# Will this change to a Trainium2 kernel pass its check?

The kernel runs 3 model parts in a row (tinyllama, hgrn, minicpm2) on the 8 cores of one Trainium2 chip. It is written with Tile and Bass and kept as a source tree under src/, which a build step joins into one file. The check builds it, runs it in the instruction-level simulator with the race detector on, and compares the outputs with a reference. The source before the change passes.

## The change

~~~diff
--- a/src/common/stream.py
+++ b/src/common/stream.py
@@ -51,6 +51,8 @@
                 return tile[:, k, :]
             k -= tile.shape[1]
         raise IndexError((name, k))
+def by_columns(w, width=512):
+    return [(at, w[:, at : at + width]) for at in range(0, w.shape[1], width)]
 def by_ktiles(count, columns, chunk, parts):
     def piece(k, n):
         def fill(ins, t):
--- a/src/hgrn/plan.py
+++ b/src/hgrn/plan.py
@@ -1,7 +1,7 @@
 from src.common import vectors
 from src.common.chunks import A, B, BODY, TAIL
 from src.common.ctx import ALU, BF16, F32
-from src.common.stream import Load, by_ktiles
+from src.common.stream import Load, by_columns, by_ktiles
 from src.hgrn.config import KT
 BUFFERS = [
     ("half_bias", 8, "in", "gatesB"), ("ones_row", 256, "in", "mix"),
@@ -23,7 +23,8 @@
         src = ins[name]
         whole = src.rearrange("(c r) n -> r c n", r=192)
         pairs = src.rearrange("(j h r) n -> h r j n", h=2, r=192)
-        return [(t[:, 0:8], whole[0:128]), (t[0:64, 8:12], pairs[0, 128:192]), (t[64:128, 8:12], pairs[1, 128:192])]
+        ends = [(t[0:64, 8:12], pairs[0, 128:192]), (t[64:128, 8:12], pairs[1, 128:192])]
+        return [(t[:, c : c + 2], whole[0:128, c : c + 2]) for c in range(0, 8, 2)] + ends
     return [([128, KT, 256], fill)]
 _gate_up = by_ktiles(KT, 1024, 1, lambda ins: [(0, ins["hgrn_w_mgate"]), (512, ins["hgrn_w_mup"])])
 LOADS = [
@@ -31,7 +32,7 @@
     Load("wp2", "proj", "mix", rows_192("hgrn_w_o_own")),
     Load("wgu2", "downA", "proj3", _gate_up[:7]),
     Load("wgu2_rest", "downB", "proj3", _gate_up[7:]),
-    Load("wd2", "downB", "up3", by_ktiles(4, 1536, 1, lambda ins: [(0, ins["hgrn_w_mdown"])])),
+    Load("wd2", "downB", "up3", by_ktiles(4, 1536, 1, lambda ins: by_columns(ins["hgrn_w_mdown"]))),
 ]
 def finish_gates(cx, piece):
     t = cx.stream.arrived["wg2"][piece]
--- a/src/minicpm2/plan.py
+++ b/src/minicpm2/plan.py
@@ -24,14 +24,15 @@
 def past(cx, name, b, k):
     return cx.stream.arrived[name][b // STEP][:, b % STEP, k * 64 : k * 64 + 64]
 def _down(ins, t):
-    return [(t[:], ins["minicpm2_w_down"].rearrange("(k p) n -> p k n", p=120))]
+    w = ins["minicpm2_w_down"].rearrange("(k p) n -> p k n", p=120)
+    return [(t[:, k, at : at + 512], w[:, k, at : at + 512]) for k in range(4) for at in range(0, 1536, 512)]
 LOADS = [
     Load("k_past", "tail", "qkv3", _past("minicpm2_k_past")),
     Load("wq3", "tail", "qkv3", by_ktiles(KT, 320, 4, lambda ins: [(at, ins["minicpm2_w_" + x]) for at, x in ((0, "q"), (192, "k"), (256, "v"))])),
-    Load("v_past", "qkv3", "mix", _past("minicpm2_v_past")),
-    Load("wp3", "qkv3", "proj3", rows_192("minicpm2_w_o_own")),
+    Load("v_past", "tail", "mix", _past("minicpm2_v_past")),
+    Load("wp3", "tail", "proj3", rows_192("minicpm2_w_o_own")),
     Load("wgu3", "scores", "up3", by_ktiles(KT, 960, 1, lambda ins: [(0, ins["minicpm2_w_gate"]), (480, ins["minicpm2_w_up"])])),
-    Load("wd3", "up3", "up3", [([120, 4, 1536], _down)]),
+    Load("wd3", "mix", "up3", [([120, 4, 1536], _down)]),
 ]
 EXCHANGES = {
     "m": [("m_full", "", [128, 8, SEQS], BF16), ("m_half", "", [128, 9, SEQS], BF16)],
--- a/src/schedule.py
+++ b/src/schedule.py
@@ -116,27 +116,26 @@
     go(up, project2.run(cx, B, B, 5), sent, mlp2.down(cx, A, (2, 3, 4)))
     few, scale, turning = mlp2.few(cx, TAIL, (0, 1)), mlp2.row(cx, B), cache.turn(cx, (0, 1, 2, 3))
     cx.stream.hold(some(few, 1))
-    cx.stream.feed("wq3", "k_past")
+    cx.stream.feed("wq3", "k_past", "v_past", "wp3")
     go(few)
     some(scale, 1)
     go(mlp2.up(cx, B, (4, 5), scale), finish2.reduce(cx, TAIL, TAIL, 6), turning)
 def minicpm2(cx):
     asking, scored, mixed = qkv3.run(cx), scores.run(cx), mix.run(cx)
     cx.stream.hold(some(asking, 1))
-    cx.stream.feed("v_past", "wp3")
     go(project2.run(cx, BODY, C, 6), asking)
+    cx.stream.feed("wgu3")
     some(scored, 1)
-    cx.stream.feed("wgu3")
-    go(mlp2.down(cx, B, (4, 5, 6)), scored, mixed)
+    go(mlp2.down(cx, B, (4, 5, 6)), scored)
+    cx.stream.feed("wd3")
+    go(mixed)
     scale = mlp2.row(cx, BODY)
     some(scale, 1)
     go(mlp2.up(cx, BODY, (2, 3), scale))
     go(project3.run(cx), mlp2.down(cx, BODY, (4, 5, 6)))
     go(finish2.reduce(cx, A, A, 1), finish2.reduce(cx, B, B, 2))
     raised = mlp3.up(cx)
-    cx.stream.hold(some(raised, 1))
-    cx.stream.feed("wd3")
-    some(raised, 11)
+    some(raised, 12)
     finish2.turn(cx, A, 1)
     finish2.turn(cx, B, 3)
     go(raised, mlp3.down(cx), finish2.reduce(cx, BODY, BODY, 2))
--- a/src/tinyllama/plan.py
+++ b/src/tinyllama/plan.py
@@ -1,6 +1,6 @@
 from src.common.chunks import ALL
 from src.common.ctx import BF16, F32
-from src.common.stream import Load, by_ktiles
+from src.common.stream import Load, by_columns, by_ktiles
 from src.tinyllama.config import HIDDEN, KT, TT
 BUFFERS = [
     ("junk", 4096, "in", "attn"), ("h1", 12288, "in", "attn"),
@@ -24,10 +24,10 @@
 def _kv_piece(ins, t):
     return [(t[:, i], ins["tinyllama_w_" + x].rearrange("(p kt) n -> p kt n", kt=KT)) for i, x in enumerate("kv")]
 def _down_last(ins, t):
-    return [(t[0:64, 0], ins["tinyllama_w_down"][640:704])]
+    return [(t[0:64, 0, at : at + 512], part) for at, part in by_columns(ins["tinyllama_w_down"][640:704])]
 def _pad(nc, t):
     nc.vector.memset(t[64:128, 0], 0.0)
-_down = by_ktiles(5, 2048, 1, lambda ins: [(0, ins["tinyllama_w_down"][0:640])])
+_down = by_ktiles(5, 2048, 1, lambda ins: by_columns(ins["tinyllama_w_down"][0:640]))
 def _x_piece(tile):
     def fill(ins, t):
         return [(t[:], ins["tinyllama_x"][tile * 128 : tile * 128 + 128])]
~~~

## Review

The diff adds by_columns to src/common/stream.py and moves the loads v_past, wp3, wgu3 and wd3 to earlier places. This look opens src/common/stream.py around that hunk: how does a Load pick its memory, what does feed issue, and what do hold and the phase names in a Load mean?

~~~text
$ cat -n src/common/stream.py | sed -n '1,75p'
1	from concourse import mybir
2	from src.common.ctx import BF16
3	RING = 6
4	class Load:
5	    def __init__(self, name, first, last, pieces, aside=False):
6	        self.name, self.first, self.last, self.pieces, self.aside = name, first, last, pieces, aside
7	    def buffers(self):
8	        out = []
9	        for i, (shape, *_) in enumerate(self.pieces):
10	            size = 2
11	            for n in shape[1:]:
12	                size *= n
13	            out.append((f"{self.name}.{i}", size, self.first, self.last))
14	        return out
15	class Stream:
16	    def __init__(self, cx, loads):
17	        self.cx, self.turn, self.gate, self.depth = cx, 0, None, RING
18	        self.loads = {load.name: load for load in loads}
19	        self.arrived = {load.name: [] for load in loads}
20	        self.ring = [cx.tc.alloc_semaphore(f"weights{i}") for i in range(RING)]
21	    def feed(self, *names, count=None):
22	        for name in names:
23	            todo = self.loads[name].pieces[len(self.arrived[name]) :]
24	            for shape, fill, *prepare in todo[:count]:
25	                self._start(name, shape, fill, *prepare)
26	    def hold(self, instruction):
27	        self.gate = instruction
28	    def _start(self, name, shape, fill, prepare=None):
29	        cx, aside = self.cx, self.loads[name].aside
30	        if aside:
31	            semaphore, queue = cx.tc.alloc_semaphore(f"aside {name}{len(self.arrived[name])}"), cx.nc.scalar
32	        else:
33	            semaphore, queue = self.ring[self.turn % self.depth], cx.nc.sync
34	            self.turn += 1
35	        tile = cx.tile(f"{name}.{len(self.arrived[name])}", shape, BF16)
36	        parts = fill(cx.ins, tile)
37	        if prepare is not None:
38	            prepare(cx.nc, tile)
39	        with cx.tc.tile_critical(name="load", done={(semaphore, 16 * len(parts)): [tile]}):
40	            section = cx.tc.active_crit_inst
41	            for dst, src in parts:
42	                queue.dma_start(out=dst, in_=src).then_inc(semaphore, 16)
43	        if self.gate is not None and not aside:
44	            how = mybir.DependencyInfo(mybir.DependencyClass.Sync, mybir.DependencyReason.DATA)
45	            cx.tc.add_manual_dep(section, self.gate.ins.name, how, reason="weights held for an exchange")
46	            self.gate = None
47	        self.arrived[name].append(tile)
48	    def ktile(self, name, k, *more):
49	        for tile in [tile for load in (name, *more) for tile in self.arrived[load]]:
50	            if k < tile.shape[1]:
51	                return tile[:, k, :]
52	            k -= tile.shape[1]
53	        raise IndexError((name, k))
54	def by_ktiles(count, columns, chunk, parts):
55	    def piece(k, n):
56	        def fill(ins, t):
57	            out = []
58	            for at, src in parts(ins):
59	                src = src.rearrange("(kt p) n -> p kt n", p=128)[:, k : k + n]
60	                out.append((t[:, :, at : at + src.shape[2]], src))
61	            return out
62	        return [128, n, columns], fill
63	    return [piece(k, min(chunk, count - k)) for k in range(0, count, chunk)]
~~~

Each piece of a load that is not aside takes one of the ring semaphores by turn and issues its parts on nc.sync; an aside piece gets a semaphore of its own and nc.scalar. Either expects 16 per part; hold gates the next piece that is not aside. Memory comes from cx.tile and the phase names, not shown here. Following cx.tile, buffers and the phase names of the diff: where are the phases ordered and the tiles placed?

~~~text
$ grep -rnE 'def tile\(|buffers\(\)|BUFFERS|"up3"|"scores"|"qkv3"|RING|\.depth|Arena|alloc_semaphore|def release|def place' src
src/minicpm2/plan.py:5:BUFFERS = [
src/minicpm2/plan.py:6:    ("kT3", PAIRS * 642 * 2, "tail", "scores"),
src/minicpm2/plan.py:7:    ("h3", KT * 24 * 2, "qkv3", "qkv3"), ("flat3", 1280, "qkv3", "qkv3"), ("angles3", 128, "proj2", "qkv3"),
src/minicpm2/plan.py:8:    ("rot3", 1024, "qkv3", "qkv3", 3), ("turned3", 512, "qkv3", "qkv3"), ("new_v", 128, "proj2", "mix"),
src/minicpm2/plan.py:9:    ("qz", 1880, "proj2", "scores"), ("own3", 48, "proj2", "mix"), ("spread3", 48, "mix", "mix"),
src/minicpm2/plan.py:10:    ("p3", 1284, "scores", "mix"), ("pT3", 720, "mix", "mix"), ("p_new", 144, "proj2", "mix"),
src/minicpm2/plan.py:12:    ("m_full", 384, "qkv3", "proj3"), ("m_half", 448, "qkv3", "proj3"),
src/minicpm2/plan.py:13:    ("xn3", 192, "proj3", "proj3"), ("sq3", 96, "proj3", "proj3"), ("x4", 100, "proj2", "fin3"), ("x4_all", 832, "qkv3", "fin3"),
src/minicpm2/plan.py:14:    ("h4", KT * 24 * 2, "up3", "up3"), ("side3", 960, "up3", "up3"), ("hid3", 960, "up3", "up3"), ("hidT3", 192, "up3", "up3"),
src/minicpm2/plan.py:15:    ("part3", 768, "up3", "fin3"), ("y2", 768, "fin3", "fin3"), ("recv3", 6144, "qkv3", "fin3"), ("landing", 12288, "qkv3", "fin3"), ("y1_own", 1536, "mix", "fin3"),
src/minicpm2/plan.py:29:    Load("k_past", "tail", "qkv3", _past("minicpm2_k_past")),
src/minicpm2/plan.py:30:    Load("wq3", "tail", "qkv3", by_ktiles(KT, 320, 4, lambda ins: [(at, ins["minicpm2_w_" + x]) for at, x in ((0, "q"), (192, "k"), (256, "v"))])),
src/minicpm2/plan.py:31:    Load("v_past", "qkv3", "mix", _past("minicpm2_v_past")),
src/minicpm2/plan.py:32:    Load("wp3", "qkv3", "proj3", rows_192("minicpm2_w_o_own")),
src/minicpm2/plan.py:33:    Load("wgu3", "scores", "up3", by_ktiles(KT, 960, 1, lambda ins: [(0, ins["minicpm2_w_gate"]), (480, ins["minicpm2_w_up"])])),
src/minicpm2/plan.py:34:    Load("wd3", "up3", "up3", [([120, 4, 1536], _down)]),
src/schedule.py:12:BUFFERS = consts.BUFFERS + p1.BUFFERS + p2.BUFFERS + p3.BUFFERS + [b for load in LOADS for b in load.buffers()]
src/schedule.py:25:    places = arena.solve(BUFFERS)
src/schedule.py:50:    cx.stream.depth = 3
src/common/ctx.py:11:    def tile(self, name, shape, dtype, chunk=""):
src/common/stream.py:3:RING = 6
src/common/stream.py:17:        self.cx, self.turn, self.gate, self.depth = cx, 0, None, RING
src/common/stream.py:20:        self.ring = [cx.tc.alloc_semaphore(f"weights{i}") for i in range(RING)]
src/common/stream.py:31:            semaphore, queue = cx.tc.alloc_semaphore(f"aside {name}{len(self.arrived[name])}"), cx.nc.scalar
src/common/stream.py:33:            semaphore, queue = self.ring[self.turn % self.depth], cx.nc.sync
src/common/consts.py:4:BUFFERS = [
src/common/consts.py:21:    ("sq", 512, "proj", "qkv3", 3),
src/common/timeline.py:10:    "qkv3", "scores", "mix", "proj3",
src/common/timeline.py:11:    "up3", "fin3",
src/common/pipeline.py:25:        cx.live[name] = cx.tc.alloc_semaphore(name.replace(" ", "_"))
src/tinyllama/plan.py:5:BUFFERS = [
src/tinyllama/plan.py:15:    ("y0", 512, "upC", "qkv3", 3), ("y0_rows", 4096, "gatesA", "tail", 2),
src/build.py:181:    def place(name):
src/hgrn/plan.py:6:BUFFERS = [
src/hgrn/plan.py:14:    ("xn2", 1024, "gatesA", "up3", 4), ("xg2", 512, "gatesA", "mix", 4), ("xg2_allA", 4096, "upA", "tail"), ("xg2_allB", 4096, "upA", "scores"),
src/hgrn/plan.py:15:    ("xg2_allT", 768, "upA", "tail"), ("xg2_allD", 3328, "qkv3", "proj3"),
src/hgrn/plan.py:16:    ("row4", 512, "gatesB", "proj3", 4), ("hid2", 1024, "gatesB", "up3", 4),
src/hgrn/plan.py:17:    ("part2", 4096, "tail", "up3", 3), ("part2T", 768, "tail", "up3"),
src/hgrn/plan.py:18:    ("recv2A", 4096, "upA", "up3"), ("recv2T", 768, "upA", "qkv3"), ("recv2B", 4096, "qkv3", "up3"), ("recv2D", 3328, "qkv3", "up3"),
src/hgrn/plan.py:19:    ("y1", 1536, "proj2", "fin3"), ("x3", 100, "proj2", "up3"), ("x3_all", 832, "upA", "qkv3"),
(41 lines in all)
~~~

The matches point to src/schedule.py: line 12 gathers the buffers, line 25 solves the places with arena, and line 50 sets the stream's depth to 3. The phase lists are in src/common/timeline.py. This look follows those lines: where does depth change?

~~~text
$ cat -n src/schedule.py | sed -n '1,80p'
1	from concourse import bass, mybir
2	from src.common import arena, consts, matmul, vectors
3	from src.common.chunks import A, ALL, B, BODY, C, TAIL
4	from src.common.ctx import BF16, F32, Ctx
5	from src.common.exchange import Exchange
6	from src.common.stream import Stream
7	from src.common.weave import run as go, some
8	from src.tinyllama import plan as p1, inputs, qkv as qkv1, attention, project as project1, mlp as mlp1, finish as finish1
9	from src.hgrn import plan as p2, gates, scan, project as project2, mlp as mlp2, finish as finish2
10	from src.minicpm2 import plan as p3, cache, qkv as qkv3, scores, mix, project as project3, mlp as mlp3, finish as finish3
11	LOADS = vectors.LOADS + p1.LOADS + p2.LOADS + p3.LOADS
12	BUFFERS = consts.BUFFERS + p1.BUFFERS + p2.BUFFERS + p3.BUFFERS + [b for load in LOADS for b in load.buffers()]
13	EXCHANGES = p1.EXCHANGES | p2.EXCHANGES | p3.EXCHANGES
14	GROUPS = (
15	    ("mixA", "mixB", "xg1A", "xg1 sums A", "mixC", "xg1B", "xg1 sums B", "xg1C", "xg1 sums C"),
16	    (
17	        "part1A", "y0A", "y0 sums A", "part1B", "part1C", "y0B", "y0 sums B", "zA", "y0C", "y0 sums C", "zB", "xg2A",
18	        "xg2 sums A", "zT", "xg2T", "xg2 sums T", "xg2B", "xg2 sums B", "zD", "part2A", "part2T", "x3",
19	    ),
20	    ("xg2D", "xg2 sums D", "part2B", "m", "x4", "part2D", "y2"),
21	)
22	UP, DOWN = (6, 0, 1, 2), (3, 4, 5)
23	ORDERED = {getattr(mybir.EngineType, e) for e in ("PE", "Activation", "DVE", "Pool", "SP")}
24	def run(tc, ins, outs):
25	    places = arena.solve(BUFFERS)
26	    with tc.tile_pool(name="arena", bufs=1) as sbuf, tc.psum_pool(name="banks", bufs=1) as psum:
27	        cx = Ctx(tc, dict(ins), outs, sbuf, psum, places)
28	        owned = bass.ds((cx.pid % 6) * 256, 256)
29	        for name in ("hgrn_w_o", "minicpm2_w_o"):
30	            cx.ins[name + "_own"] = cx.ins[name][:, owned]
31	        for name in vectors.OWNED:
32	            cx.ins[name + "_own"] = cx.ins[name][owned]
33	        cx.ins["tinyllama_x_own"] = cx.ins["tinyllama_x"][:, bass.ds(cx.pid * 256, 256)]
34	        cx.stream = Stream(cx, LOADS)
35	        with tc.manual_schedule(engines=ORDERED):
36	            start(cx)
37	            tinyllama(cx)
38	            hgrn(cx)
39	            minicpm2(cx)
40	            cx.exchange.finish()
41	def start(cx):
42	    consts.warm(cx)
43	    consts.identity(cx, "ident", BF16)
44	    consts.identity(cx, "ident32", F32)
45	    inputs.load(cx)
46	    cx.stream.feed("vec_rows", "wo1")
47	    cx.stream.feed("wgu1", count=4)
48	    cx.stream.feed("x_own", "own_rows", "bias_o")
49	    cx.stream.feed("wgu1", count=3)
50	    cx.stream.depth = 3
51	    cx.exchange = Exchange(cx, [[(name, EXCHANGES[name]) for name in group] for group in GROUPS])
52	def tinyllama(cx):
53	    consts.build(cx)
54	    qkv1.prepare(cx)
55	    matmul.keep_warm(cx, 7168, 4)
56	    woven = attention.run(cx)
57	    some(woven, 1)
58	    vectors.turn(cx)
59	    gates.prepare(cx)
60	    a, b, c = (project1.run(cx, chunk, n) for n, chunk in enumerate(ALL))
61	    cx.stream.hold(some(a, 1))
62	    cx.stream.feed("wgu1", count=2)
63	    go(a, woven)
64	    some(b, 3)
65	    up, scale = mlp1.up_by_rows(cx, A, (3, 4, 5)), mlp1.row(cx, A)
66	    cx.stream.hold(some(up, 1))
67	    cx.stream.feed("wgu1", "wd1", "wg2", "wp2")
68	    go(b)
69	    some(up, 6)
70	    some(scale, 1)
71	    some(up, 3)
72	    go(scale)
73	    scale = mlp1.row(cx, B)
74	    some(up, 2)
75	    some(scale, 1)
76	    some(up, 2)
77	    go(scale, up)
78	    up, scale = mlp1.up(cx, B, UP), mlp1.row(cx, C)
79	    some(up, 1)
80	    some(c, 3)
~~~

The same matches show cx.tile defined at src/common/ctx.py:11, with the phase names behind it in src/common/timeline.py and the solver in arena. This look goes on from src/schedule.py:81 through the rest of that file: in which order do feed, hold and the generators run around the hunks?

~~~text
$ cat -n src/schedule.py | sed -n '81,150p'
81	    some(up, 1)
82	    go(c, up)
83	    cx.stream.feed("wgu2")
84	    go(mlp1.down(cx, A, DOWN))
85	    some(scale, 1)
86	    up, summed = mlp1.up(cx, C, UP, scale), finish1.reduce(cx, A, 3)
87	    for unit in range(3):
88	        last = some(up, 1)
89	        p2.finish_gates(cx, 2 * unit)
90	        p2.finish_gates(cx, 2 * unit + 1)
91	    cx.stream.hold(last)
92	    go(summed)
93	def hgrn(cx):
94	    cx.stream.feed("wgu2_rest", "wd2")
95	    go(mlp1.down(cx, B, DOWN), mlp1.down(cx, C, DOWN))
96	    gated, summed = gates.run(cx, A, (6, 0, 1, 2, 4)), finish1.reduce(cx, B, 5)
97	    some(gated, 2)
98	    some(summed, 1)
99	    go(gated, summed, scan.run(cx, A, [A]))
100	    stored = finish1.store(cx, A, (3, 5))
101	    some(stored, 2)
102	    go(finish1.reduce(cx, C, 3))
103	    go(gates.run(cx, B, (6, 0, 1, 2, 4)), scan.run(cx, B, [B]))
104	    a, sent, up = project2.run(cx, A, A, 3), scan.run(cx, C, [TAIL, BODY]), mlp2.up(cx, A, (3, 4), mlp2.row(cx, A))
105	    some(a, 2)
106	    gated = gates.run(cx, C, (5, 6, 0, 1, 2))
107	    some(gated, 2)
108	    go(a, gated)
109	    some(sent, 1)
110	    qkv3.prepare(cx)
111	    go(stored, finish1.store(cx, B, (3, 5)))
112	    stored = finish1.store(cx, C, (5, 6))
113	    some(stored, 2)
114	    some(up, 2)
115	    go(project2.run(cx, TAIL, C, 6), stored)
116	    go(up, project2.run(cx, B, B, 5), sent, mlp2.down(cx, A, (2, 3, 4)))
117	    few, scale, turning = mlp2.few(cx, TAIL, (0, 1)), mlp2.row(cx, B), cache.turn(cx, (0, 1, 2, 3))
118	    cx.stream.hold(some(few, 1))
119	    cx.stream.feed("wq3", "k_past")
120	    go(few)
121	    some(scale, 1)
122	    go(mlp2.up(cx, B, (4, 5), scale), finish2.reduce(cx, TAIL, TAIL, 6), turning)
123	def minicpm2(cx):
124	    asking, scored, mixed = qkv3.run(cx), scores.run(cx), mix.run(cx)
125	    cx.stream.hold(some(asking, 1))
126	    cx.stream.feed("v_past", "wp3")
127	    go(project2.run(cx, BODY, C, 6), asking)
128	    some(scored, 1)
129	    cx.stream.feed("wgu3")
130	    go(mlp2.down(cx, B, (4, 5, 6)), scored, mixed)
131	    scale = mlp2.row(cx, BODY)
132	    some(scale, 1)
133	    go(mlp2.up(cx, BODY, (2, 3), scale))
134	    go(project3.run(cx), mlp2.down(cx, BODY, (4, 5, 6)))
135	    go(finish2.reduce(cx, A, A, 1), finish2.reduce(cx, B, B, 2))
136	    raised = mlp3.up(cx)
137	    cx.stream.hold(some(raised, 1))
138	    cx.stream.feed("wd3")
139	    some(raised, 11)
140	    finish2.turn(cx, A, 1)
141	    finish2.turn(cx, B, 3)
142	    go(raised, mlp3.down(cx), finish2.reduce(cx, BODY, BODY, 2))
143	    finish2.turn(cx, C, 3)
144	    go(finish3.run(cx))
~~~

Depth falls to 3 at line 50, so from then on the loads share three semaphores. wd3 loses its hold (lines 137-138), and the hold of line 125 now reaches wgu3, with v_past and wp3 moved up to line 119. Following arena.solve: which rules let two tiles share bytes?

~~~text
$ grep -rnE '^.+$' src/common/arena.py
1:import random
2:from src.common.timeline import STAGE
3:LIMIT = 207 * 1024
4:ALIGN = 32
5:TRIES = 4000
6:def solve(buffers):
7:    rows = []
8:    for name, size, first, last, *slots in buffers:
9:        step, slots = -(-size // ALIGN) * ALIGN, slots[0] if slots else 1
10:        rows.append((step * slots, name, STAGE[first], STAGE[last], step, slots))
11:    assert len({r[1] for r in rows}) == len(rows), "two buffers share a name"
12:    tops = []
13:    for seed in range(TRIES):
14:        shuffle = random.Random(seed)
15:        weight = {r[1]: r[0] * (r[3] - r[2] + 2) * shuffle.uniform(0.4, 1.0) for r in rows}
16:        places, top = _place(sorted(rows, key=lambda r: (-weight[r[1]], r[1])))
17:        if top <= LIMIT:
18:            return places
19:        tops.append(top)
20:    raise AssertionError(f"no room: {min(tops)}; needed by stage {_needed(rows)}")
21:def _place(rows):
22:    placed, places = [], {}
23:    for total, name, first, last, step, slots in rows:
24:        at = 0
25:        for low, high in sorted((o, o + t) for o, t, f, l in placed if f <= last and first <= l):
26:            if at + total <= low:
27:                break
28:            at = max(at, high)
29:        placed.append((at, total, first, last))
30:        places[name] = (at, step, slots)
31:    return places, max(o + t for o, t, _, _ in placed)
32:def _needed(rows):
33:    return {stage: sum(r[0] for r in rows if r[2] <= n <= r[3]) for stage, n in STAGE.items()}
~~~

arena.solve shares bytes only between buffers whose stage intervals are disjoint (lines 23-28), and raises when 4000 tries exceed 207 KiB. So stage order and the wait of a new tile decide two hazards: overwriting a live tile, and lack of room. Following STAGE in src/common/timeline.py, what is the whole stage order?

~~~text
$ grep -rnE '^.+$' src/common/timeline.py
1:NAMES = (
2:    "in", "attn",
3:    "proj",
4:    "upA", "upB", "downA", "upC",
5:    "downB",
6:    "gatesA",
7:    "gatesB",
8:    "proj2",
9:    "tail",
10:    "qkv3", "scores", "mix", "proj3",
11:    "up3", "fin3",
12:)
13:STAGE = {name: n for n, name in enumerate(NAMES)}
14:FIRST, LAST = NAMES[0], NAMES[-1]
~~~

timeline.py gives tail, qkv3, scores, mix, proj3, up3, fin3 in a row, so buffers ending at gatesB or proj2 may still lie under v_past and wp3, those ending at scores under wd3; those ending at tail may no longer lie under the first two, nor those ending at mix or proj3 under wd3. Following cx.tile from stream.py:35 to src/common/ctx.py:11: how does a tile that takes old bytes get tied to the readers of the earlier tile?

~~~text
$ cat -n src/common/ctx.py | sed -n '1,50p'
1	from concourse import mybir
2	BF16, F32, I32 = mybir.dt.bfloat16, mybir.dt.float32, mybir.dt.int32
3	ALU, ACT = mybir.AluOpType, mybir.ActivationFunctionType
4	BANK = 2048
5	class Ctx:
6	    def __init__(self, tc, ins, outs, sbuf, psum, places):
7	        self.tc, self.nc, self.ins, self.outs = tc, tc.nc, ins, outs
8	        self.sbuf, self.psum, self.places = sbuf, psum, places
9	        self.live, self.turns = {}, {}
10	        self.pid = self.nc.sync.partition_id()
11	    def tile(self, name, shape, dtype, chunk=""):
12	        place = name + chunk if name + chunk in self.places else name
13	        offset, step, slots = self.places[place]
14	        turn = self.turns.get(place, 0)
15	        self.turns[place] = turn + 1
16	        size = 2 if dtype == BF16 else 4
17	        for n in shape[1:]:
18	            size *= n
19	        assert size <= step, f"{name}: {size} bytes in a buffer of {step}"
20	        t = self.sbuf.tile(list(shape), dtype, offset=offset + (turn % slots) * step, name=f"{name}{turn}")
21	        self.live[name + chunk] = t
22	        return t
23	    def __getitem__(self, name):
24	        return self.live[name]
25	    def bank(self, shape, dtype, ring):
26	        turn = self.turns.get(ring, 0)
27	        self.turns[ring] = turn + 1
28	        return self.psum.tile(list(shape), dtype, offset=ring[turn % len(ring)] * BANK, name=f"bank{ring[turn % len(ring)]}")
~~~

ctx.tile passes a fixed offset to the Tile pool (line 20), so the waits for old readers are Tile's own, likely by emission order. The diff also raises 16 * len(parts) per semaphore (stream.py:39). Following tile_critical and done from that line into the library: how are done counts accumulated and kept apart between loads on one semaphore?

~~~text
$ grep -rnE 'def tile_critical|max_sem|MAX_SEM|sem.*(65535|32767|4095|1023|255)|[Ss]emaphore.*(max|limit|overflow|exceed|wrap)|done: *dict|in done\b|done\.items|outstanding' lib/concourse
(library or docs, not printed)
~~~

Those lines did not show how counts accumulate; they point to tile_critical at lib/concourse/tile_rust.pyi:849 with done at line 854. This look follows that pointer: do the documented semantics say whether a second section on a semaphore waits for the first, and whether increments of a later load can meet an earlier wait?

~~~text
$ cat -n lib/concourse/tile_rust.pyi | sed -n '845,924p'
(library or docs, not printed)
~~~

The stub at lines 849-855 gives the signature of tile_critical alone, so the semantics of done stay open. Following the same argument, done, into docs/: what do the pages say of several sections on one semaphore and of the order in which queue transfers complete?

~~~text
$ grep -rnE 'tile_critical|done=|done\b.*semaphore|semaphore.*done\b|manual_schedule|semaphore.*(value|maximum|limit|bits)|same queue|in-flight|DMA ring|descriptors?.*(limit|ring|most)' docs
(library or docs, not printed)
~~~

The docs point to engines/05-dma-engines.md:152, where two transfers in flight on one semaphore can pass a wait early; whether Tile separates its sections was not shown. Following the shifted boundaries, wgu3 before line 128 and wd3 before mixed: which lines touch tiles whose last stage is qkv3 or scores, and are any in scores.py or mix.py?

~~~text
$ grep -rnE '^ .*(cx|tile|live).*"(x3_all|x3|recv2|y0|sq|h3|flat3|angles3|rot3|turned3|kT3|qz|xg2_all|k_past|wq3|v_past)"|past\(cx' src
src/minicpm2/mix.py:24:                weights, values = (pT[:, k], past(cx, "v_past", b, k)) if k < BLOCKS else (p_new, new_v[:])
src/minicpm2/plan.py:24:def past(cx, name, b, k):
src/minicpm2/cache.py:7:    kT = cx.tile("kT3", [128, PAIRS, 642], BF16)
src/minicpm2/cache.py:11:            blocks = [(k * 128, past(cx, "k_past", 2 * j + two, k)) for k in range(BLOCKS)]
src/minicpm2/scores.py:5:    nc, kT, qz = cx.nc, cx["kT3"], cx["qz"]
src/minicpm2/qkv.py:6:    a = cx.tile("angles3", [SEQS, 2, 32], BF16)
src/minicpm2/qkv.py:9:    nc.gpsimd.memset(cx.tile("qz", [128, 940], BF16)[:], 0.0)
src/minicpm2/qkv.py:26:    h, scale = gained(cx, cx["x3_all"], "minicpm2_g_a", "h3")
src/minicpm2/qkv.py:29:        last = nc.tensor.matmul(ps[:], lhsT=h[:, k // 2, k % 2, :], rhs=cx.stream.ktile("wq3", k), start=k == 0, stop=k == KT - 1)
src/minicpm2/qkv.py:30:    flat = cx.tile("flat3", [SEQS, 5, 2, 32], F32)
src/minicpm2/qkv.py:37:    nc, a = cx.nc, cx["angles3"]
src/minicpm2/qkv.py:39:    out = cx.tile("turned3", [SEQS, 4, 2, 32], BF16)
src/minicpm2/qkv.py:41:    straight, crossed = cx.tile("rot3", [SEQS, 4, 2, 32], F32), cx.tile("rot3", [SEQS, 4, 2, 32], F32)
src/minicpm2/qkv.py:48:    nc, kT, qz = cx.nc, cx["kT3"], cx["qz"]
src/schedule.py:119:    cx.stream.feed("wq3", "k_past")
src/schedule.py:126:    cx.stream.feed("v_past", "wp3")
src/common/residual.py:20:    nc, n, sq = cx.nc, chunk.n, cx["sq" + name + chunk.name]
src/tinyllama/project.py:22:    sq, xn = cx.tile("sq", [128, 2, n], BF16, name + chunk.name), cx.tile(to, [128, 2, n], F32, chunk.name)
src/tinyllama/finish.py:6:    y = cx.tile("y0", [128, 2, n], BF16, chunk.name)
src/tinyllama/finish.py:8:    residual.gather(cx, chunk, y, "y0")
src/tinyllama/finish.py:9:    sq = cx.tile("sq", [128, 2, n], BF16, "y0" + chunk.name)
src/tinyllama/finish.py:12:    residual.send_sums(cx, chunk, "y0")
src/hgrn/gates.py:25:    glu.silu_scaled(cx, ps["y0"][:], row[:], sides[0][:])
src/hgrn/mlp.py:7:    x, n = cx["xg2_all" + part.name], part.n
src/hgrn/mlp.py:35:    recv = cx["recv2" + part.name]
src/hgrn/mlp.py:38:    nc, x, n, scale = cx.nc, cx["xg2_all" + part.name], part.n, row(cx, part)
src/hgrn/project.py:7:    y = cx["y0" + whole.name][:, :, within(chunk, whole)]
src/hgrn/finish.py:7:    residual.reduce_received(cx, cx["recv2" + part.name], old, y[:, :, part.lo : part.lo + part.n], (bank,))
src/hgrn/finish.py:13:    x3, sq = cx["x3"], cx.tile("sq", [128, 2, 24], BF16)
src/hgrn/finish.py:17:    cx.exchange.send_words("x3", cx["x3_all"], x3)
~~~

Readers of x3_all, h3, turned3 and rot3 sit in qkv.py, of k_past in cache.py; kT3 is allocated in cache.py, qz is set to zero in qkv.py, and both are taken up in qkv.py and scores.py; mix.py shows v_past alone. Room in arena.solve stays open. Following the shifted first stages: what sizes are live in tail, qkv3, scores and mix, with v_past, wp3 and wd3 added, against 207 KiB?

~~~text
$ grep -rnE '^    (\(|Load\().*("(tail|qkv3|scores|mix|proj3|up3|fin3)"|LAST)|^(STEP|KT|PAIRS|BLOCKS|SEQS)\b.*=|\[128, STEP|, STEP,' src
src/minicpm2/config.py:4:KT, OWNERS, PAIRS, BLOCKS = 12, 6, 12, 5
src/minicpm2/plan.py:6:    ("kT3", PAIRS * 642 * 2, "tail", "scores"),
src/minicpm2/plan.py:7:    ("h3", KT * 24 * 2, "qkv3", "qkv3"), ("flat3", 1280, "qkv3", "qkv3"), ("angles3", 128, "proj2", "qkv3"),
src/minicpm2/plan.py:8:    ("rot3", 1024, "qkv3", "qkv3", 3), ("turned3", 512, "qkv3", "qkv3"), ("new_v", 128, "proj2", "mix"),
src/minicpm2/plan.py:9:    ("qz", 1880, "proj2", "scores"), ("own3", 48, "proj2", "mix"), ("spread3", 48, "mix", "mix"),
src/minicpm2/plan.py:10:    ("p3", 1284, "scores", "mix"), ("pT3", 720, "mix", "mix"), ("p_new", 144, "proj2", "mix"),
src/minicpm2/plan.py:11:    ("m4", 768, "mix", "mix"), ("mA", 48, "mix", "fin3"), ("mB", 48, "mix", "fin3"),
src/minicpm2/plan.py:12:    ("m_full", 384, "qkv3", "proj3"), ("m_half", 448, "qkv3", "proj3"),
src/minicpm2/plan.py:13:    ("xn3", 192, "proj3", "proj3"), ("sq3", 96, "proj3", "proj3"), ("x4", 100, "proj2", "fin3"), ("x4_all", 832, "qkv3", "fin3"),
src/minicpm2/plan.py:14:    ("h4", KT * 24 * 2, "up3", "up3"), ("side3", 960, "up3", "up3"), ("hid3", 960, "up3", "up3"), ("hidT3", 192, "up3", "up3"),
src/minicpm2/plan.py:15:    ("part3", 768, "up3", "fin3"), ("y2", 768, "fin3", "fin3"), ("recv3", 6144, "qkv3", "fin3"), ("landing", 12288, "qkv3", "fin3"), ("y1_own", 1536, "mix", "fin3"),
src/minicpm2/plan.py:17:STEP = 3
src/minicpm2/plan.py:22:        return [128, STEP, BLOCKS * 64], fill
src/minicpm2/plan.py:29:    Load("k_past", "tail", "qkv3", _past("minicpm2_k_past")),
src/minicpm2/plan.py:30:    Load("wq3", "tail", "qkv3", by_ktiles(KT, 320, 4, lambda ins: [(at, ins["minicpm2_w_" + x]) for at, x in ((0, "q"), (192, "k"), (256, "v"))])),
src/minicpm2/plan.py:31:    Load("v_past", "qkv3", "mix", _past("minicpm2_v_past")),
src/minicpm2/plan.py:32:    Load("wp3", "qkv3", "proj3", rows_192("minicpm2_w_o_own")),
src/minicpm2/plan.py:33:    Load("wgu3", "scores", "up3", by_ktiles(KT, 960, 1, lambda ins: [(0, ins["minicpm2_w_gate"]), (480, ins["minicpm2_w_up"])])),
src/minicpm2/plan.py:34:    Load("wd3", "up3", "up3", [([120, 4, 1536], _down)]),
src/common/consts.py:5:    ("ident", 256, FIRST, LAST),
src/common/consts.py:6:    ("ident32", 512, FIRST, LAST),
src/common/consts.py:7:    ("ones32", 512, FIRST, LAST),
src/common/consts.py:8:    ("ones", 2, FIRST, LAST),
src/common/consts.py:9:    ("power", 4, FIRST, LAST),
src/common/consts.py:10:    ("warm", 1024, FIRST, LAST),
src/common/consts.py:14:    ("vec", 44 * 4, FIRST, LAST),
src/common/consts.py:15:    ("tiny", 32, FIRST, LAST, 40),
src/common/consts.py:16:    ("sums", 512, "proj", "proj3", 4),
src/common/consts.py:17:    ("sums_all", 512, FIRST, "proj3", 10),
src/common/consts.py:18:    ("pre", 2048, "upA", "proj3", 2),
src/common/consts.py:19:    ("side", 512, "upA", "proj3", 2),
src/common/consts.py:20:    ("lift", 256, "upA", "proj3", 2),
src/common/consts.py:21:    ("sq", 512, "proj", "qkv3", 3),
src/common/vectors.py:25:    Load("bias_o", "in", "mix", [([1, 256], lambda ins, t: [(t[:], ins["hgrn_b_o_own"].unsqueeze(0))])]),
src/tinyllama/config.py:3:KT, TT = D // 128, TOKENS // 128
src/tinyllama/plan.py:15:    ("y0", 512, "upC", "qkv3", 3), ("y0_rows", 4096, "gatesA", "tail", 2),
src/tinyllama/attention.py:7:PAIRS = HEADS // 2
src/hgrn/plan.py:7:    ("half_bias", 8, "in", "gatesB"), ("ones_row", 256, "in", "mix"),
src/hgrn/plan.py:11:    ("z", 256, "gatesA", "mix", 6), ("z_fullA", 2048, "upA", "proj2"), ("z_halfA", 2304, "upA", "proj2"),
src/hgrn/plan.py:12:    ("z_fullB", 2048, "upA", "proj2"), ("z_halfB", 2304, "upA", "proj2"), ("z_fullT", 384, "upA", "tail"), ("z_halfT", 448, "upA", "tail"),
(51 lines in all)
~~~

The last lines gave sizes but were cut at 40 of 51 matches, so no full total for a stage exists. The printed wd3 size is 4 * 1536 * 2 = 12288 bytes, new in mix and proj3; v_past and wp3 join tail. Room, Tile's release waits and its handling of shared semaphores stay open, weighed as likely harmless. Does the check on the changed kernel agree?

## Verdict

1. The change splits the loads of down weights by columns and those of rows_192 by pairs of k-tiles, starts v_past and wp3 in tail, feeds wgu3 before the first step of scored, and wd3 before mixed without a hold. 2. Values: stream.py:58-60 places each part at its own offset by src.shape[2]; the new slices cover the same columns. stream.py:39-42 counts 16 per part, so expected and issued increments agree. 3. Overwrite: arena.py:23-28 shares bytes between disjoint stages. Formerly wgu3 came after one step of scored and wd3 after one of raised. Now wgu3 follows asking: the matched readers of x3_all, wq3, turned3 and rot3 lie in qkv.py, that of k_past in cache.py, whose turning ends at schedule.py:122. wd3 follows scored, whose kT3 and qz appear in cache.py, qkv.py and scores.py. Names built at run time were not traced, and buffers ending in proj2 were not opened: open, likely harmless. 4. Holds: the one of schedule.py:125 now reaches wgu3 through stream.py:43-46, an earlier instruction; this wait points backwards in emission order, so a cycle through it is unlikely. 5. Semaphores: after schedule.py:50 three are shared; docs warn of two transfers in flight on one. Tile's separation of sections was not read: open. 6. Room: arena.py:20 raises above 207 KiB; the sizes were cut off, so this is open and weighs most. wd3 adds 12288 bytes in mix and proj3, after k_past and wq3 have ended; a fit is likely.

Forecast: passes.

## The check

~~~text
tile_stack_tinyllama_hgrn_minicpm2.py: 42 modules, 1571 lines
Relative error of output 0 in the simulator: 5.338e-03
Relative error of output 1 in the simulator: 7.073e-03
Relative error of output 2 in the simulator: 7.207e-03
1 passed
~~~

## What the pass rests on

The check passed with relative errors from 5.338e-03 to 7.207e-03. The choice of bytes by stage, such as mix for wd3 in src/minicpm2/plan.py, is a candidate for what safety rests on. Following the offset passed at ctx.py:20 into docs/: what does Tile do when a new tile overlaps an older tile that is still to be read?

~~~text
$ grep -rnE 'offset=|same bytes|overlap.*tile|tile.*overlap|tile slot|released? .*tile' docs/programming-models/02-tile.md
grep: docs/programming-models/02-tile.md: No such file or directory
~~~

There is no file at that path, so the question of overlapping tiles is unanswered. Over the whole of docs/: which lines describe a tile at a fixed offset that overlaps an older one?

~~~text
$ grep -rnE 'offset=N|offset=.*(tile|pool)|overlapping tiles?|tile slot|potentially conflicting|same bytes.*tile' docs
(library or docs, not printed)
~~~

The matches point to docs/trainium-docs/programming-models/02-tile.md:48-61: overlapping tiles at fixed offsets are allowed, and the first write of a new tile waits for earlier written ones. The rest of the rule was cut off. Following that pointer: what happens there to a later read of the older tile, and is the overlap refused?

~~~text
$ cat -n docs/trainium-docs/programming-models/02-tile.md | sed -n '46,64p'
(library or docs, not printed)
~~~

Lines 48-62 of 02-tile.md show that a new tile's first write waits for the last use of earlier written tiles on its bytes, and that an instruction which reads one tile and writes another, where the two lie on shared bytes, is refused at the build. The other candidate is the count at stream.py:39. What does that page say of done in tile_critical and of a count that is too low?

~~~text
$ grep -rnE 'done=|`done`|done\[|done\b.*(increment|count|section)' docs/trainium-docs/programming-models/02-tile.md
(library or docs, not printed)
~~~

The matches show that, by line 147 of 02-tile.md, a value in done is relative to the count at which its section begins, which lets several sections use one semaphore, and that line 149 divides the ordering under done between Tile and the kernel. Following that pointer: what of that order is left to the kernel when a value covers only some of the section's increments?

~~~text
$ cat -n docs/trainium-docs/programming-models/02-tile.md | sed -n '134,166p'
(library or docs, not printed)
~~~

Lines 147-161 of 02-tile.md show that an increment of a semaphore listed in done waits until the previous section's count on it is complete, and that Tile refuses the build where it is able to count the increments of the body and they do not come to the highest value listed. The full count stays listed here with no tile, while the tile is tied to 16. Does the race detector then report the early readers?

stream.py:39 ties each tile to 16 * len(parts), so that a reader waits for every part. The change rests on it: wd3 became 12 transfers (4 * 3) and wp3 six, all on one semaphore per load. With the tile tied to 16 and the full count kept for the section, a reader waits for 16 of the 192 increments of wd3. The increments of several parts in flight can meet that wait, and later columns may not have landed.

~~~diff
--- a/src/common/stream.py
+++ b/src/common/stream.py
@@ -36,7 +36,7 @@
         parts = fill(cx.ins, tile)
         if prepare is not None:
             prepare(cx.nc, tile)
-        with cx.tc.tile_critical(name="load", done={(semaphore, 16 * len(parts)): [tile]}):
+        with cx.tc.tile_critical(name="load", done={(semaphore, 16 * len(parts)): [], (semaphore, 16): [tile]}):
             section = cx.tc.active_crit_inst
             for dst, src in parts:
                 queue.dma_start(out=dst, in_=src).then_inc(semaphore, 16)
~~~

The build should succeed and the run should fail in the race detector: likely SemaphoreRace, since increments of different parts can meet the wait for 16; less likely RaceCondition on a weight tile with several parts.

~~~text
tile_stack_tinyllama_hgrn_minicpm2.py: 42 modules, 1571 lines
E   concourse.bass_interp.WorkerRaceCondition: Worker process crashed during simulation: 1 (exit code 1), 2 (exit code 1), 3 (exit code 1), 4 (exit code 1), 5 (exit code 1), 6 (exit code 1), 7 (exit code 1), 8 (exit code 1)
E   Worker 1 raised bass_rust.SemaphoreRace: DVE (I-375) waits for semaphore $105 weights4 >= 16, which can be met by SP (I-141) (incremented it to 16) and also by SP (I-141) (incremented it to 16), SP (I-142) (incremented it to 32), SP (I-187) (incremented it to 48): on hardware the wait may pass after either.
E   (The other workers' errors are in this exception's `raised`, and on stderr.)
1 failed
~~~

## Why

In src/common/stream.py, line 42 adds 16 per part and line 39 ties a tile to 16 * len(parts), so splitting wd3 into twelve transfers raises the listed count with it. With tiles tied to 16 and the full count still listed, the run ended in SemaphoreRace: a DVE wait for weights4 >= 16 could be met by SP I-141, and also by I-141, I-142 and I-187 together. After src/schedule.py:50 the ring takes weights0 to weights2, so the message concerns a load fed earlier, not wd1, wp2, wd2, wp3 or wd3, which the change splits. The try bears out the full count for this kernel, but not for those loads; the moved feeds, the removed hold and the new stages were not isolated.

In these runs, tying each tile to the full count of its parts held, and tying it to the first 16 failed.

Read before the verdict: src/common/stream.py:1-75, src/schedule.py:1-80, src/schedule.py:81-150, src/common/ctx.py:1-50, lib/concourse/tile_rust.pyi:845-924.
